# Will this change to a Trainium2 kernel pass its check?

The kernel runs 3 model parts in a row (gte, moonl, ernie) on the 8 cores of one Trainium2 chip. It is written with Tile and Bass and kept as a source tree under src/, which a build step joins into one file. The check builds it, runs it in the instruction-level simulator with the race detector on, and compares the outputs with a reference. The source before the change passes.

## The change

~~~diff
--- a/src/common/attention.py
+++ b/src/common/attention.py
@@ -27,6 +27,7 @@
             mix(n - 2)
         if i < len(ahead):
             score(ahead[i])
+        a.beside_pe(n)
     for n in (last - 1, last):
         pe.wait_ge(s.p, a.t0 + n + 1)
         mix(n)
@@ -48,6 +49,7 @@
             for out, cols in a.weights(h, i):
                 last = act.activation(out, a.bank_t(h, i)[:, cols], ACT.Exp, scale=a.scale)
             last.then_inc(s.p, 1)
+            a.beside_act(a.t * h + i)
 def dve(k, a):
     dve, s = k.nc.vector, k.s
     def maxima(n):
--- a/src/common/sems.py
+++ b/src/common/sems.py
@@ -7,7 +7,7 @@
     "zb", "nz", "ns", "nc", "nq", "ng", "nl", "nr", "nt", "no",
     "mtd", "op", "gt", "up", "ga", "hd", "dn", "pt", "su",
     "ro", "mt8", "mtp", "mtc", "lt", "la", "lx", "lz", "ltt", "rk", "rq", "qx", "lp", "kn", "ke", "qo_d", "qo_a", "ko", "rx", "y1", "y3",
-    "fh", "fg", "fa", "fd", "fp", "fs", "mz",
+    "fx", "fh", "fg", "fa", "fd", "fp", "fs", "mz",
     "kp", "kev_a", "kev_d", "ep", "er", "em", "ew", "en", "er3", "ex", "eh", "ed", "ef", "ey",
     "rwp", "rw", "rwa",
     "hi", "xa", "xx1", "xs1", "xps", "xp1_1", "xp1_2", "xp1_3", "l0", "xk", "xl", "xn", "xr", "xm", "xx2", "xp2_1", "xp2_2", "xp2_3", "l1", "l1b", "xf1", "xp3_1", "xp3_2", "xp3_3", "xo", "xh", "x2A", "xf", "sent",
--- a/src/ernie/attn.py
+++ b/src/ernie/attn.py
@@ -7,7 +7,6 @@
     return k.bank.f32(b, COLS * n).rearrange("p (t c) -> p t c", c=COLS)
 def pe(k):
     pe, e, s = k.nc.tensor, k.e, k.s
-    landed(k, pe, "vc")
     pe.wait_ge(s.er, 3)
     new = k.bank.f32(5, COLS)
     for j in range(SEQ):
@@ -32,6 +31,7 @@
     for t in range(NK):
         last = pe.matmul(k.bank.f32(4, COLS), k.c.ones[:], e.pT[:, t, :], start=t == 0, stop=t == NK - 1)
     last.then_inc(s.ep, 1)
+    landed(k, pe, "vc")
     for j in range(SEQ):
         k.fill(1)
         for t in range(NK):
--- a/src/ernie/keys.py
+++ b/src/ernie/keys.py
@@ -1,28 +1,29 @@
 from src.common.stream import landed
 GROUPS = [list(range(g, min(g + 4, 66))) for g in range(0, 66, 4)]
-EARLY, LATE = range(8), range(8, len(GROUPS))
-ON_DVE = (0, 2, 4, 6, 9, 12, 15)
+EARLY, BESIDE, LATE = range(5), range(5, 13), range(13, len(GROUPS))
+ON_DVE = (0, 2, 4, 13, 15)
 ON_ACT = tuple(g for g in range(len(GROUPS)) if g not in ON_DVE)
+HALF = 8
 def bank(k, g):
-    return k.bank.f32(((4, 5, 6, 7) if g in EARLY else (2, 3, 4, 7))[g % 4], 128 * len(GROUPS[g]))
-def copied(k, engine, g):
-    for sem, groups in ((k.s.kev_d, ON_DVE), (k.s.kev_a, ON_ACT)):
-        if g in groups:
-            engine.wait_ge(sem, groups.index(g) + 1)
-def gates(gate, s, part):
-    return [gate(sem, sum(g <= part[-1] for g in groups)) for sem, groups in ((s.kev_d, ON_DVE), (s.kev_a, ON_ACT))]
+    return k.bank.f32(3 if g in BESIDE else (4, 5, 6, 7)[g % 4] if g in EARLY else (2, 3, 4, 7)[g - LATE[0]], 128 * len(GROUPS[g]))
+def before(g):
+    return g - 1 if g in BESIDE[1:] else {EARLY[4]: EARLY[0], LATE[1]: BESIDE[-1]}.get(g)
+def gates(gate, s, n):
+    return [gate(sem, sum(g < n for g in groups)) for sem, groups in ((s.kev_d, ON_DVE), (s.kev_a, ON_ACT))]
 def pe(k, part):
     pe, e, s = k.nc.tensor, k.e, k.s
-    if part[0] == 0:
-        landed(k, pe, "kc")
-        pe.wait_ge(s.lx, 1)
-        pe.wait_ge(s.lz, 1)
-        pe.wait_ge(s.rw, 1)
-    if part[0] == LATE[0]:
-        landed(k, pe, "kc2")
     for g in part:
-        if g - 4 in (EARLY if g in EARLY else LATE):
-            copied(k, pe, g - 4)
+        if g == EARLY[0]:
+            landed(k, pe, "kc")
+            pe.wait_ge(s.lx, 1)
+            pe.wait_ge(s.lz, 1)
+            pe.wait_ge(s.rw, 1)
+        if g == HALF:
+            landed(k, pe, "kc2")
+        if before(g) is not None:
+            for sem, groups in ((s.kev_d, ON_DVE), (s.kev_a, ON_ACT)):
+                if before(g) in groups:
+                    pe.wait_ge(sem, groups.index(before(g)) + 1)
         for x, n in enumerate(GROUPS[g]):
             last = pe.matmul(bank(k, g)[:, 128 * x : 128 * x + 128], e.kc[:, n // 11, n % 11, :], k.c.id[:], start=True, stop=True)
         last.then_inc(s.kp, 1)
--- a/src/ernie/oproj.py
+++ b/src/ernie/oproj.py
@@ -16,7 +16,7 @@
             last = pe.matmul(out(k)[:, m, :], e.ewo[:, g, m * 128 : m * 128 + 128], e.emix[:, g::8], start=g == 0, stop=g == 7)
     last.then_inc(s.ep, 1)
     k.fill(48)
-    pe.wait_ge(s.nq, 7)
+    pe.wait_ge(s.nq, 8)
     for t in range(8):
         last = pe.matmul(k.bank.f32(5, 3), k.c.ones[:], e.esq2[:, t, :], start=t == 0, stop=t == 7)
     last.then_inc(s.ns, 1)
@@ -34,8 +34,8 @@
     act, e, s = k.nc.scalar, k.e, k.s
     act.wait_ge(s.ex, 3)
     act.activation(e.esq2[:], e.ex2[:], ACT.Square).then_inc(s.nq, 1)
-    act.wait_ge(s.ns, 10)
-    act_rstd(k, k.bank.f32(5, 3), 1024, k.c.eps[:, 1:2], 6, e.ers2[:])
+    act.wait_ge(s.ns, 11)
+    act_rstd(k, k.bank.f32(5, 3), 1024, k.c.eps[:, 1:2], 7, e.ers2[:])
 def dve(k):
     dve, e, s = k.nc.vector, k.e, k.s
     dve.wait_ge(s.ep, OUT)
@@ -47,8 +47,8 @@
     dve.wait_ge(s.ex, 3)
     dve.tensor_tensor(e.exg2[:], e.ex2[:], cast(col(k, "ernie_g_m"), 3), op=ALU.mult).then_inc(s.ng, 1)
     dve.tensor_copy(e.x2A[:, 0, :], e.ex2[:].rearrange("p t n -> p (t n)")).then_inc(s.ef, 1)
-    dve.wait_ge(s.ng, 7)
-    dve.wait_ge(s.nr, 7)
+    dve.wait_ge(s.ng, 8)
+    dve.wait_ge(s.nr, 8)
     dve.tensor_tensor(e.eh2[:], e.exg2[:], spread(e.ers2[:], 1, 8), op=ALU.mult).then_inc(s.no, 1)
 def dve_rows(k):
     dve, e, s = k.nc.vector, k.e, k.s
--- a/src/ernie/qkv.py
+++ b/src/ernie/qkv.py
@@ -7,11 +7,11 @@
     act, e, s = k.nc.scalar, k.e, k.s
     act.wait_ge(s.y3, 1)
     act.activation(e.esq[:], e.x6[:], ACT.Square).then_inc(s.nq, 1)
-    act.wait_ge(s.ns, 9)
-    act_rstd(k, k.bank.f32(7, 6), 1024, k.c.eps[:, 1:2], 5, e.ers[:])
+    act.wait_ge(s.ns, 10)
+    act_rstd(k, k.bank.f32(7, 6), 1024, k.c.eps[:, 1:2], 6, e.ers[:])
 def pe(k):
     pe, e, s = k.nc.tensor, k.e, k.s
-    pe.wait_ge(s.nq, 6)
+    pe.wait_ge(s.nq, 7)
     for t in range(8):
         last = pe.matmul(k.bank.f32(7, 6).rearrange("p (s n) -> p s n", s=2), k.c.ones[:], e.esq[:, :, t, :], start=t == 0, stop=t == 7)
     last.then_inc(s.ns, 1)
@@ -34,8 +34,8 @@
     dve, e, s = k.nc.vector, k.e, k.s
     dve.wait_ge(s.y3, 1)
     dve.tensor_tensor(e.exg[:], e.x6[:], spread(cast(col(k, "ernie_g_a"), 3), 1, 2), op=ALU.mult).then_inc(s.ng, 1)
-    dve.wait_ge(s.ng, 6)
-    dve.wait_ge(s.nr, 6)
+    dve.wait_ge(s.ng, 7)
+    dve.wait_ge(s.nr, 7)
     dve.tensor_tensor(e.eh6[:], e.exg[:], spread(e.ers[:].rearrange("p (s n) -> p s n", s=2), 2, 8), op=ALU.mult).then_inc(s.no, 1)
 def dve_turn(k):
     dve, e, s = k.nc.vector, k.e, k.s
--- a/src/gte/attn.py
+++ b/src/gte/attn.py
@@ -34,7 +34,8 @@
     def normal(h):
         return g.mix[:, :, 64 * h : 64 * h + 64], bank_v(h)[:, :, 0:64], bank_v(h)[:, :, 64], g.rc[:, h % 2, :]
     return SimpleNamespace(tiles=TILES, t=5, slots=2, m0=0, t0=0, h0=0, scores=scores, scores_t=scores_t, values=values, bank_m=bank_m, bank_t=bank_t,
-                           weights=lambda h, i: weights(g, h, i), scale=SCALE, mx=g.mx, diag=g.diag, normal=normal)
+                           weights=lambda h, i: weights(g, h, i), scale=SCALE, mx=g.mx, diag=g.diag, normal=normal,
+                           beside_pe=lambda n: None, beside_act=lambda n: None)
 def pe(k, a):
     k.nc.tensor.wait_ge(k.s.rp, 15)
     k.nc.tensor.wait_ge(k.s.vv, 3)
--- a/src/gte/oproj.py
+++ b/src/gte/oproj.py
@@ -11,7 +11,7 @@
     pe, g, s = k.nc.tensor, k.g, k.s
     landed(k, pe, "gwo")
     pe.wait_ge(s.pcd, 3)
-    warm.keep(k, 13, 5)
+    warm.keep(k, 6, 5)
     pe.wait_ge(s.xa, 2 * GOT)
     blocks = [(half, j) for half in range(2) for j in range(4)]
     for half, j in blocks:
@@ -32,7 +32,7 @@
     norms.ln_pe_mean(k, [(s.zb, 1, g.zb[:])], mean)
     warm.keep(k, 4, 5)
     norms.ln_pe_squares(k, 0, 0, g.sq[:], squares)
-    warm.keep(k, 13, 5)
+    warm.keep(k, 6, 5)
 def turned(k):
     return k.bank.bf(2, 480).rearrange("p (t n) -> p t n", t=6)
 def act(k):
--- a/src/gte/side.py
+++ b/src/gte/side.py
@@ -2,6 +2,7 @@
 from src.common.consts import col
 from src.common.exchange import GOT
 from src.common.isa import ALU
+from src.ernie import keys
 from src.gte.config import CFG, HIDDEN, SIDE
 COLS = 4 * SIDE
 RUN, PART, SUMS = 5, 4, 3
@@ -60,24 +61,25 @@
     k.nc.vector.wait_ge(k.s.su, SUMS + 3)
     norms.ln_dve_sum(k, k.g.x1F[:], received(k)[:, 2], k.g.zbS[:], k.g.zS[:])
 def sums(k):
-    return k.bank.f32(0, SIDE), k.bank.f32(0, SIDE, at=SIDE)
+    return k.bank.f32(2, SIDE), k.bank.f32(7, SIDE)
 def pe_mean(k):
-    k.nc.tensor.wait_ge(k.s.dg, 16)
+    k.nc.tensor.wait_ge(k.s.kev_a, len(keys.ON_ACT))
+    k.nc.tensor.wait_ge(k.s.kev_d, len(keys.ON_DVE))
     norms.ln_pe_mean(k, [(k.s.zb, 3, k.g.zbS[:])], sums(k)[0])
 def dve_center(k):
-    norms.ln_dve_center(k, 2, 1, k.g.zS[:], k.g.cS[:], sums(k)[0])
+    norms.ln_dve_center(k, 2, 3, k.g.zS[:], k.g.cS[:], sums(k)[0])
 def act_squares(k):
     norms.ln_act_squares(k, 2, k.g.cS[:], k.g.sqS[:])
 def pool_gain(k):
-    norms.ln_pool(k, 2, 1, k.g.cS[:], k.g.xgS[:], col(k, "gte_g_m"))
+    norms.ln_pool(k, 2, 3, k.g.cS[:], k.g.xgS[:], col(k, "gte_g_m"))
 def pe_squares(k):
-    norms.ln_pe_squares(k, 2, 1, k.g.sqS[:], sums(k)[1])
+    norms.ln_pe_squares(k, 2, 3, k.g.sqS[:], sums(k)[1])
 def act_rstd(k):
-    norms.ln_act_rstd(k, 2, 1, 768, k.g.rsS[:], sums(k)[1], k.c.eps[:, 0:1])
+    norms.ln_act_rstd(k, 2, 3, 768, k.g.rsS[:], sums(k)[1], k.c.eps[:, 0:1])
 def dve_out(k):
-    norms.ln_dve_out(k, 2, 1, k.g.cS[:], k.g.xgS[:], k.g.rsS[:], col(k, "gte_b_m"), ((k.g.y0S[:], slice(0, SIDE)),))
+    norms.ln_dve_out(k, 2, 3, k.g.cS[:], k.g.xgS[:], k.g.rsS[:], col(k, "gte_b_m"), ((k.g.y0S[:], slice(0, SIDE)),))
 def turned(k):
-    return k.bank.bf(6, 768, rows=(0, SIDE))
+    return k.bank.bf(3, 768, rows=(0, SIDE))
 def pe_rows(k):
     pe, s = k.nc.tensor, k.s
     pe.wait_ge(s.no, norms.Y0S)
--- a/src/moonl/attn.py
+++ b/src/moonl/attn.py
@@ -1,11 +1,12 @@
 from types import SimpleNamespace
 from src.common import attention, exchange
 from src.common.exchange import SENT
+from src.ernie import keys
 from src.moonl.config import BLOCKS, SCALE
 def describe(k):
     nc, m = k.nc, k.m
     def bank_m(n):
-        return k.bank.f32(n % 4, 128 * (n % 4 + 1))
+        return k.bank.f32(n % 3, 128 * (n % 4 + 1))
     def bank_t(h, b):
         return k.bank.f32(4 + b % 2, 512 - 128 * b)
     def scores(n):
@@ -30,8 +31,9 @@
         return last
     def normal(h):
         return m.mix[:, :, 64 * h : 64 * h + 64], bank_v(h)[:, :, 0:64], bank_v(h)[:, :, 64], m.mrc[:, h]
-    return SimpleNamespace(tiles=((0, 1, 2, 3), (4, 5, 6, 7)), t=4, slots=4, m0=8, t0=15, h0=3, scores=scores, scores_t=scores_t, values=values, bank_m=bank_m, bank_t=bank_t,
-                           weights=weights, scale=SCALE, mx=m.mmx, diag=m.mdiag, normal=normal)
+    return SimpleNamespace(tiles=((0, 1, 2, 3), (4, 5, 6, 7)), t=4, slots=3, m0=8, t0=15, h0=3, scores=scores, scores_t=scores_t, values=values, bank_m=bank_m, bank_t=bank_t,
+                           weights=weights, scale=SCALE, mx=m.mmx, diag=m.mdiag, normal=normal,
+                           beside_pe=lambda n: keys.pe(k, keys.BESIDE[n : n + 1]), beside_act=lambda n: keys.act(k, keys.BESIDE[n : n + 1]))
 def pe(k, a):
     pe, s = k.nc.tensor, k.s
     pe.wait_ge(s.ke, 2)
--- a/src/moonl/first.py
+++ b/src/moonl/first.py
@@ -1,10 +1,12 @@
 from src.common import exchange
+from src.common.consts import col
 from src.common.exchange import GOT
-from src.common.isa import ALU, BF, spread
-from src.common.norms import TABLES
+from src.common.isa import ALU, BF, cast, spread
+from src.common.norms import TABLES, rms_act, rms_pe
 from src.common.stream import landed
-from src.ernie import keys
+from src.gte import side
 from src.moonl.config import CFG, FIRST, HIDDEN
+from src.moonl.inp import x
 SLOT = (1, 0, 2, 3)
 OWN = SLOT.index(0)
 N = 8 * FIRST
@@ -17,14 +19,28 @@
     return k.bank.f32(6, 8 * COLS).rearrange("p (m b n) -> p b m n", m=8, b=len(SLOT))
 def columns(ap):
     return ap.rearrange("p (t n) -> p t n", t=8)
-def dve_copy(k):
-    k.nc.vector.tensor_copy(columns(residual(k)[:, OWN]), k.m.x2[:, :, 0:FIRST]).then_inc(k.s.fh, 1)
+def own(k):
+    return columns(residual(k)[:, OWN])
+def dve_residual(k, out):
+    dve = k.nc.vector
+    for a, b in ((0, 6), (6, 8)):
+        dve.tensor_tensor(own(k)[:, a:b], out[:, a:b, 0:FIRST], x(k, a, b - 1)[:, :, 0:FIRST], op=ALU.add).then_inc(k.s.fx, 1)
+def act_norm(k):
+    act, m, s = k.nc.scalar, k.m, k.s
+    act.wait_ge(s.fx, 2)
+    rms_act(k, 2, 1, own(k), columns(m.fsq[:]), m.frs[:], k.bank.f32(6, FIRST), 8, k.c.eps[:, 1:2])
+def pe_squares(k):
+    rms_pe(k, 2, 1, columns(k.m.fsq[:]), k.bank.f32(6, FIRST), range(8))
 def dve_norm(k):
-    m, s = k.m, k.s
-    k.nc.vector.tensor_tensor(normed(k)[:, OWN], m.xg2[:, :, 0:FIRST], spread(m.rs2[:, 0:FIRST], 1, 8), op=ALU.mult).then_inc(s.fh, 1)
+    dve, m, s = k.nc.vector, k.m, k.s
+    dve.wait_ge(s.fx, 2)
+    dve.tensor_tensor(columns(m.fxg[:]), own(k), cast(col(k, "moonl_g_m"), FIRST), op=ALU.mult).then_inc(s.ng, 1)
+    dve.wait_ge(s.ng, 4)
+    dve.wait_ge(s.nr, 4)
+    dve.tensor_tensor(normed(k)[:, OWN], columns(m.fxg[:]), spread(m.frs[:], 1, 8), op=ALU.mult).then_inc(s.fh, 1)
 def pool_send(k):
     m, s = k.m, k.s
-    k.nc.gpsimd.wait_ge(s.fh, 2)
+    k.nc.gpsimd.wait_ge(s.fh, 1)
     exchange.to_die(k, [(x, m.hF[:, SLOT.index(x)], m.hF[:, OWN], s.xf1) for x in range(1, 4)], s.sent)
 def pool_clear(k):
     k.nc.gpsimd.wait_ge(k.s.op, 1)
@@ -33,9 +49,7 @@
     pe, m, s = k.nc.tensor, k.m, k.s
     for name in ("mwg", "mwu", "mwd"):
         landed(k, pe, name)
-    pe.wait_ge(s.kev_a, len(keys.ON_ACT))
-    pe.wait_ge(s.kev_d, len(keys.ON_DVE))
-    pe.wait_ge(s.fh, 2)
+    pe.wait_ge(s.fh, 1)
     pe.wait_ge(s.xf1, 3 * GOT)
     for w, b in ((m.mwg, 4), (m.mwu, 5)):
         out = k.bank.f32(b, len(HIDDEN) * COLS).rearrange("p (f b n) -> p f b n", f=len(HIDDEN), b=len(SLOT))
@@ -43,6 +57,7 @@
             for t in range(8):
                 last = pe.matmul(out[:, f], w[:, t, first : first + 128], normed(k)[:, :, t, :], start=t == 0, stop=t == 7)
         last.then_inc(s.fg, 1)
+    side.pe_squares(k)
     pe.wait_ge(s.fa, 2)
     out = k.bank.f32(6, 8 * COLS).rearrange("p (m c) -> p m c", m=8)
     for f in range(len(HIDDEN)):
@@ -50,13 +65,16 @@
             last = pe.matmul(out[:, i], m.mwd[:, f, i * 128 : i * 128 + 128], m.fhid[:, f, :], start=f == 0 and i == 0, stop=f == len(HIDDEN) - 1 and i == 7)
         k.fill(1)
     last.then_inc(s.fd, 1)
-    k.fill(24)
+    k.fill(20)
+    side.pe_rows(k)
 def act(k):
     act, m, s = k.nc.scalar, k.m, k.s
     act.preload_act_table(CFG.FUNC)
+    side.act_squares(k)
     act.wait_ge(s.fg, 1)
     act.activation(m.fact[:], k.bank.f32(4, len(HIDDEN) * COLS), CFG.FUNC).then_inc(s.fa, 1)
     act.preload_act_table_set(TABLES)
+    side.act_rstd(k)
 def dve(k):
     dve, m, s = k.nc.vector, k.m, k.s
     dve.wait_ge(s.fg, 2)
@@ -68,6 +86,7 @@
         b = SLOT.index(x)
         dve.tensor_tensor(columns(m.fu[:, j]), columns(residual(k)[:, b]), down(k)[:, b], op=ALU.add).then_inc(s.fs, 1)
     flat = lambda ap: ap.rearrange("p j n -> p (j n)")
+    side.dve_out(k)
     for x in range(1, 4):
         dve.wait_ge(s.fs, x + 1)
         dve.wait_ge((s.xp3_1, s.xp3_2, s.xp3_3)[x - 1], 2 * GOT if x == 3 else GOT)
@@ -79,4 +98,5 @@
     two, three = SLOT.index(2), SLOT.index(3)
     exchange.to_die(k, [(1, m.frecv[:, 0], m.fpart[:, 0:2], s.xp3_1), (2, m.frecv[:, 1], m.fpart[:, two : three + 1], s.xp3_2),
                         (3, m.frecv[:, 2, 0], m.fpart[:, three], s.xp3_3), (3, m.frecv[:, 2, 1], m.fpart[:, two], s.xp3_3)], s.s_f2)
+    side.pool_rows(k)
 
--- a/src/moonl/oproj.py
+++ b/src/moonl/oproj.py
@@ -15,11 +15,7 @@
     landed(k, pe, "mwo")
     pe.wait_ge(s.dg, 16)
     pe.wait_ge(s.nm, 5)
-    keys.pe(k, keys.LATE[0:3])
-    side.pe_mean(k)
-    keys.pe(k, keys.LATE[3:6])
-    side.pe_squares(k)
-    keys.pe(k, keys.LATE[6:9])
+    keys.pe(k, keys.LATE)
     pe.wait_ge(s.xm, GOT)
     for r in range(8):
         last = pe.transpose(k.bank.bf(6, 512)[:, 64 * r : 64 * r + 64], m.mixR[:, r, :], k.c.id[:64, :64])
@@ -30,44 +26,34 @@
         for r in range(8):
             last = pe.matmul(out(k)[:, j, :], m.mwo[:, r, j * 128 : j * 128 + 128], m.mixT[:, r, :], start=r == 0, stop=r == 7)
     last.then_inc(s.op, 1)
-    warm.keep(k, 2, 5)
-    side.pe_rows(k)
-    rms_pe(k, 3, 1, m.sq2[:], k.bank.f32(1, 64), range(8))
-    warm.keep(k, 7, 5)
+    first.pe_squares(k)
+    rms_pe(k, 2, 2, m.sq2[:], k.bank.f32(1, 64), range(8))
+    side.pe_mean(k)
+    warm.keep(k, 4, 5)
 def act(k):
-    m = k.m
-    keys.act(k, keys.LATE[0:3])
-    side.act_squares(k)
-    keys.act(k, keys.LATE[3:6])
-    side.act_rstd(k)
-    keys.act(k, keys.LATE[6:9])
-    k.nc.scalar.wait_ge(k.s.mtd, 3)
-    k.nc.scalar.copy(m.mixT[:].rearrange("p r n -> p (r n)"), k.bank.bf(6, 512)).then_inc(k.s.mtd, 1)
-    k.nc.scalar.wait_ge(k.s.rx, 2)
-    rms_act(k, 3, 1, m.x2[:], m.sq2[:], m.rs2[:], k.bank.f32(1, 64), 8, k.c.eps[:, 1:2])
+    m, s = k.m, k.s
+    keys.act(k, keys.LATE)
+    k.nc.scalar.wait_ge(s.mtd, 3)
+    k.nc.scalar.copy(m.mixT[:].rearrange("p r n -> p (r n)"), k.bank.bf(6, 512)).then_inc(s.mtd, 1)
+    first.act_norm(k)
+    k.nc.scalar.wait_ge(s.rx, 2)
+    rms_act(k, 2, 2, m.x2[:], m.sq2[:], m.rs2[:], k.bank.f32(1, 64), 8, k.c.eps[:, 1:2])
 def dve(k):
     dve, m, s = k.nc.vector, k.m, k.s
+    keys.dve(k, keys.LATE)
     side.dve_total(k)
-    keys.dve(k, keys.LATE[0:3])
-    side.dve_center(k)
-    keys.dve(k, keys.LATE[3:6])
-    side.dve_out(k)
-    keys.dve(k, keys.LATE[6:9])
     dve.wait_ge(s.op, 2)
+    first.dve_residual(k, out(k))
     for a, b in ((0, 5), (6, 7)):
         dve.tensor_tensor(m.x2[:, a : b + 1], out(k)[:, a : b + 1], x(k, a, b), op=ALU.add).then_inc(s.rx, 1)
+    first.dve_norm(k)
     dve.wait_ge(s.rx, 2)
     dve.tensor_tensor(m.xg2[:], m.x2[:], cast(col(k, "moonl_g_m"), 64), op=ALU.mult).then_inc(s.ng, 1)
-    first.dve_copy(k)
-    dve.wait_ge(s.ng, 5)
-    dve.wait_ge(s.nr, 5)
-    first.dve_norm(k)
-    rms_dve(k, 3, 1, m.xg2[:], m.rs2[:], m.h2[:, 0])
-    side.dve_rows(k)
+    rms_dve(k, 2, 2, m.xg2[:], m.rs2[:], m.h2[:, 0])
+    side.dve_center(k)
 def pool(k):
+    first.pool_send(k)
     side.pool_gain(k)
-    first.pool_send(k)
     k.nc.gpsimd.wait_ge(k.s.no, H2)
     exchange.to_die(k, [(x, k.m.h2[:, x], k.m.h2[:, 0], k.s.xx2) for x in range(1, 4)], k.s.sent)
-    side.pool_rows(k)
 
--- a/src/moonl/plan.py
+++ b/src/moonl/plan.py
@@ -21,5 +21,6 @@
         **stack(ACT["mpart"][0], ACT["mrecv"][0], ("sq2", (P, 8, 64), BF)), **stack(ACT["mrecv"][0], ACT["y1T"][0], ("mixT", (P, 8, 64), BF))}
 FIRST = stack(BEYOND, BEYOND + 768 + 1536, ("hF", (P, 4, 36), F32), ("frecv", (P, 3, 2, 24), BF), ("fact", (P, 72), F32), ("fhid", (P, 6, 12), BF), ("fpart", (P, 4, 24), BF), ("fu", (P, 2, 24), F32))
 FIRST_END = FIRST["fu"][0] + 192
-PLAN = {**KEEP, **MLP, **OUT, **IN, **ATT, **ACT, **LATE, **FIRST}
+FIRST_NORM = stack(FIRST["fact"][0], FIRST["fhid"][0], ("fsq", (P, 24), BF), ("fxg", (P, 24), F32), ("frs", (P, 3), F32))
+PLAN = {**KEEP, **MLP, **OUT, **IN, **ATT, **ACT, **LATE, **FIRST, **FIRST_NORM}
 
--- a/src/schedule.py
+++ b/src/schedule.py
@@ -31,14 +31,14 @@
 from src.moonl import rows as m_rows
 def loads(k):
     s, gate = k.s, stream.gate
-    out_w, gate_up, keys, queries = m_loads.out_w(k), m_loads.gate_up_w(k), e_loads.keys(k), e_loads.queries(k)
+    out_w, gate_up, down_w, keys, queries = m_loads.out_w(k), m_loads.gate_up_w(k), m_loads.down_w(k), e_loads.keys(k), e_loads.queries(k)
     items = g_loads.own(k) + m_loads.queries(k)
     items += [gate(s.s_mix, 2 * SENT)] + m_loads.latent(k) + out_w[:1]
-    items += [gate(s.s_x1, 3 * SENT)] + out_w[1:] + gate_up[:4]
-    items += [gate(s.s_part, 3 * SENT), gate(s.gt, 4)] + gate_up[4:] + keys[:3]
-    items += [gate(s.s_lat, 4 * SENT), gate(s.up, 4)] + keys[3:] + [gate(s.mz, 1)] + m_loads.down_w(k) + e_loads.key_value_w(k)
-    items += [gate(s.s_mmix, SENT)] + e_keys.gates(gate, s, e_keys.EARLY) + queries[:2]
-    items += e_keys.gates(gate, s, e_keys.LATE) + queries[2:]
+    items += [gate(s.s_x1, 3 * SENT)] + out_w[1:] + gate_up[:6]
+    items += [gate(s.s_part, 3 * SENT), gate(s.gt, 4)] + gate_up[6:] + keys[:3] + [gate(s.mz, 1)] + down_w[:1]
+    items += [gate(s.s_lat, 4 * SENT), gate(s.up, 4)] + keys[3:] + down_w[1:] + e_loads.key_value_w(k)
+    items += e_keys.gates(gate, s, e_keys.HALF) + queries[:1]
+    items += [gate(s.s_mmix, SENT)] + queries[1:2] + e_keys.gates(gate, s, len(e_keys.GROUPS)) + queries[2:]
     last = [gate(s.vp, 4), gate(s.s_f2, 4 * SENT)] + e_loads.values(k) + e_loads.out_w(k)
     return items, last + e_loads.gate_w(k) + e_loads.up_w(k) + e_loads.down_w(k)
 def sp(k):
@@ -164,6 +164,7 @@
     m_oproj.dve(k)
     m_first.dve(k)
     e_qkv.dve(k)
+    g_side.dve_rows(k)
     m_mlp.dve_up(k, (0,))
     e_qkv.dve_turn(k)
     e_attn.dve(k)
~~~

## Review

The diff renumbers the arguments of the rms and ln helpers from src.common.norms and moves the side sums to other banks. This look asks how those helpers turn their index arguments into waits on the nq, ns, nr and ng counts.

~~~text
$ cat -n src/common/norms.py | sed -n '1,80p'
1	from src.common import warm
2	from src.common.isa import ACT, ALU, cast, spread
3	TABLES = "natural_log_exp_and_others"
4	X1M, X1S, X1, X1F, Y0, H, Y0S, H2, EH6, EH2 = range(1, 11)
5	def colsum(nc, out, ones, src, tiles, start=True, stop=True):
6	    for j, t in enumerate(tiles):
7	        last = nc.tensor.matmul(out, ones, src[:, t, :], start=start and j == 0, stop=stop and j == len(tiles) - 1)
8	    return last
9	def act_rstd(k, total, count, eps, n, rs):
10	    act, s = k.nc.scalar, k.s
11	    act.activation(rs, total, ACT.Ln, bias=eps, scale=1.0 / count).then_inc(s.nl, 1)
12	    act.wait_ge(s.nl, n + 1)
13	    act.activation(rs, rs, ACT.Exp, scale=-0.5).then_inc(s.nr, 1)
14	def ln_pe_mean(k, srcs, out):
15	    for j, (sem, count, view) in enumerate(srcs):
16	        k.nc.tensor.wait_ge(sem, count)
17	        last = colsum(k.nc, out, k.c.ones[:], view, range(view.shape[1]), j == 0, j == len(srcs) - 1)
18	    last.then_inc(k.s.ns, 1)
19	def ln_pe_squares(k, ln, rms, sq, out):
20	    k.nc.tensor.wait_ge(k.s.nq, ln + rms + 1)
21	    colsum(k.nc, out, k.c.ones[:], sq, range(sq.shape[1])).then_inc(k.s.ns, 1)
22	def ln_act_squares(k, ln, c, sq):
23	    k.nc.scalar.wait_ge(k.s.nc, ln + 1)
24	    k.nc.scalar.activation(sq, c, ACT.Square).then_inc(k.s.nq, 1)
25	def ln_act_rstd(k, ln, rms, count, rs, out, eps):
26	    k.nc.scalar.wait_ge(k.s.ns, 2 * ln + rms + 2)
27	    act_rstd(k, out, count, eps, ln + rms, rs)
28	def ln_pool(k, ln, rms, c, xg, gain):
29	    pool, s = k.nc.gpsimd, k.s
30	    pool.wait_ge(s.nc, ln + 1)
31	    pool.tensor_tensor(xg, c, cast(gain, c.shape[2]), op=ALU.mult).then_inc(s.ng, 1)
32	def ln_dve_sum(k, a, b, zb, z):
33	    k.nc.vector.tensor_tensor(zb, a, b, op=ALU.add).then_inc(k.s.zb, 1)
34	    k.nc.vector.tensor_tensor(z, a, b, op=ALU.add).then_inc(k.s.nz, 1)
35	def ln_dve_center(k, ln, rms, z, c, total):
36	    dve, s = k.nc.vector, k.s
37	    n = z.shape[1]
38	    dve.wait_ge(s.ns, 2 * ln + rms + 1)
39	    dve.wait_ge(s.nz, ln + 1)
40	    dve.scalar_tensor_tensor(c, spread(total, 1, n), -1.0 / (128 * n), z, op0=ALU.mult, op1=ALU.add).then_inc(s.nc, 1)
41	def ln_dve_out(k, ln, rms, c, xg, rs, bias, outs):
42	    dve, s = k.nc.vector, k.s
43	    dve.wait_ge(s.ng, ln + rms + 1)
44	    dve.wait_ge(s.nr, ln + rms + 1)
45	    dve.tensor_tensor(c, xg, spread(rs, 1, c.shape[1]), op=ALU.mult).then_inc(s.nt, 1)
46	    dve.wait_ge(s.nt, ln + 1)
47	    for out, cols in outs:
48	        dve.tensor_tensor(out, c[:, :, cols], cast(bias, out.shape[2]), op=ALU.add).then_inc(s.no, 1)
49	def rms_act(k, ln, rms, x, sq, rs, psum, tiles, eps):
50	    act, s = k.nc.scalar, k.s
51	    act.activation(sq, x, ACT.Square).then_inc(s.nq, 1)
52	    act.wait_ge(s.ns, 2 * ln + rms + 1)
53	    act_rstd(k, psum, 128 * tiles, eps, ln + rms, rs)
54	def rms_pe(k, ln, rms, sq, psum, tiles):
55	    nc, s = k.nc, k.s
56	    nc.tensor.wait_ge(s.nq, ln + rms + 1)
57	    colsum(nc, psum, k.c.ones[:], sq, tiles).then_inc(s.ns, 1)
58	def rms_dve(k, ln, rms, xg, rs, out):
59	    dve, s = k.nc.vector, k.s
60	    dve.wait_ge(s.ng, ln + rms + 1)
61	    dve.wait_ge(s.nr, ln + rms + 1)
62	    dve.tensor_tensor(out, xg, spread(rs, 1, xg.shape[1]), op=ALU.mult).then_inc(s.no, 1)
~~~

The helpers turn the indices into waits of 2*ln+rms+k on ns and ln+rms+1 on nq, nr and ng; line 4 fixes Y0S at 7 and H2 at 8 on s.no, while the diff moves side.dve_out behind rms_dve. This look asks what side.pe_rows, dve_rows and pool_rows wait for and read.

~~~text
$ cat -n src/gte/side.py | sed -n '40,100p'
40	def act_parts(k):
41	    act, g, s = k.nc.scalar, k.g, k.s
42	    act.wait_ge(s.dn, RUN)
43	    act.copy(g.partS[:].rearrange("p x (m n) -> p x m n", m=6), down(k)[:, 1:4])
44	    act.copy(g.ownS[:], down(k)[:, 0]).then_inc(s.pt, 1)
45	def pool_parts(k):
46	    g, s = k.g, k.s
47	    k.nc.gpsimd.wait_ge(s.pt, PART)
48	    exchange.to_die(k, [(x, g.psumS[:, x - 1], g.partS[:, x - 1], s.xps) for x in range(1, 4)], s.sent)
49	def received(k):
50	    return k.g.psumS[:].rearrange("p x (t n) -> p x t n", t=6)
51	def pool_sum(k):
52	    pool, g, s = k.nc.gpsimd, k.g, k.s
53	    pool.wait_ge(s.no, norms.X1F)
54	    pool.wait_ge(s.xps, 3 * GOT)
55	    for j, more in enumerate((g.ownS[:], received(k)[:, 0], received(k)[:, 1])):
56	        if j:
57	            pool.wait_ge(s.su, SUMS + j)
58	        pool.tensor_tensor(g.x1F[:], g.x1F[:], more, op=ALU.add).then_inc(s.su, 1)
59	def dve_total(k):
60	    k.nc.vector.wait_ge(k.s.su, SUMS + 3)
61	    norms.ln_dve_sum(k, k.g.x1F[:], received(k)[:, 2], k.g.zbS[:], k.g.zS[:])
62	def sums(k):
63	    return k.bank.f32(0, SIDE), k.bank.f32(0, SIDE, at=SIDE)
64	def pe_mean(k):
65	    k.nc.tensor.wait_ge(k.s.dg, 16)
66	    norms.ln_pe_mean(k, [(k.s.zb, 3, k.g.zbS[:])], sums(k)[0])
67	def dve_center(k):
68	    norms.ln_dve_center(k, 2, 1, k.g.zS[:], k.g.cS[:], sums(k)[0])
69	def act_squares(k):
70	    norms.ln_act_squares(k, 2, k.g.cS[:], k.g.sqS[:])
71	def pool_gain(k):
72	    norms.ln_pool(k, 2, 1, k.g.cS[:], k.g.xgS[:], col(k, "gte_g_m"))
73	def pe_squares(k):
74	    norms.ln_pe_squares(k, 2, 1, k.g.sqS[:], sums(k)[1])
75	def act_rstd(k):
76	    norms.ln_act_rstd(k, 2, 1, 768, k.g.rsS[:], sums(k)[1], k.c.eps[:, 0:1])
77	def dve_out(k):
78	    norms.ln_dve_out(k, 2, 1, k.g.cS[:], k.g.xgS[:], k.g.rsS[:], col(k, "gte_b_m"), ((k.g.y0S[:], slice(0, SIDE)),))
79	def turned(k):
80	    return k.bank.bf(6, 768, rows=(0, SIDE))
81	def pe_rows(k):
82	    pe, s = k.nc.tensor, k.s
83	    pe.wait_ge(s.no, norms.Y0S)
84	    for t in range(6):
85	        last = pe.transpose(turned(k)[:, t * 128 : t * 128 + 128], k.g.y0S[:, t, :], k.c.id[:])
86	    last.then_inc(s.rwp, 1)
87	def dve_rows(k):
88	    dve, g, s = k.nc.vector, k.g, k.s
89	    dve.wait_ge(s.rwp, 2)
90	    dve.tensor_copy(g.rows[64:80], turned(k)).then_inc(s.rw, 1)
91	    dve.wait_ge(s.rw, 2)
92	    dve.tensor_copy(g.land0[:, 0, :], g.rows[:]).then_inc(s.rw, 1)
93	def pool_rows(k):
94	    k.nc.gpsimd.wait_ge(k.s.rw, 2)
95	    exchange.to_first(k, [k.g.land0[64:80, r, :] for r in range(8)], k.g.rows[64:80], k.s.l0)
~~~

Line 4 of src/common/norms.py numbers the increments of s.no, and the diff reorders two of them. This look asks which lines of src/ name s.no or its constants, so that every increment and every wait is listed.

~~~text
$ grep -rnE 's\.no\b|norms\.(X1|Y0|H)|\b(Y0S|H2|EH6|EH2)\b|rms_dve\(|ln_dve_out\(' src
src/gte/side.py:19:    k.nc.tensor.wait_ge(k.s.no, norms.X1S)
src/gte/side.py:53:    pool.wait_ge(s.no, norms.X1F)
src/gte/side.py:78:    norms.ln_dve_out(k, 2, 1, k.g.cS[:], k.g.xgS[:], k.g.rsS[:], col(k, "gte_b_m"), ((k.g.y0S[:], slice(0, SIDE)),))
src/gte/side.py:83:    pe.wait_ge(s.no, norms.Y0S)
src/gte/mlp.py:15:    pe.wait_ge(s.no, norms.X1M)
src/gte/mlp.py:48:    dve.wait_ge(s.no, norms.X1)
src/gte/mlp.py:55:    norms.ln_dve_out(k, 1, 0, c, xg, g.rs[:, 0:MAIN], col(k, "gte_b_m"), ((g.y0M[:], slice(0, MAIN)),))
src/gte/rows.py:4:    pe.wait_ge(s.no, norms.Y0)
src/gte/oproj.py:57:    norms.ln_dve_out(k, 0, 0, g.c[:], g.xg[:], g.rs[:], col(k, "gte_b_a"), ((g.x1M[:, 0], main), (g.x1S[:, 0], side), (g.x1[:], main), (g.x1F[:], side)))
src/gte/oproj.py:61:    for n, t, arrived, sent in ((norms.X1M, g.x1M, s.xx1, s.s_x1), (norms.X1S, g.x1S, s.xs1, s.sent)):
src/gte/oproj.py:62:        k.nc.gpsimd.wait_ge(s.no, n)
src/ernie/qkv.py:3:from src.common.norms import EH6, act_rstd
src/ernie/qkv.py:21:    pe.wait_ge(s.no, EH6)
src/ernie/qkv.py:39:    dve.tensor_tensor(e.eh6[:], e.exg[:], spread(e.ers[:].rearrange("p (s n) -> p s n", s=2), 2, 8), op=ALU.mult).then_inc(s.no, 1)
src/ernie/oproj.py:5:from src.common.norms import EH2, act_rstd
src/ernie/oproj.py:24:    pe.wait_ge(s.no, EH2)
src/ernie/oproj.py:52:    dve.tensor_tensor(e.eh2[:], e.exg2[:], spread(e.ers2[:], 1, 8), op=ALU.mult).then_inc(s.no, 1)
src/moonl/proj.py:11:    pe.wait_ge(s.no, H)
src/moonl/mlp.py:8:    pe.wait_ge(s.no, norms.H2)
src/moonl/inp.py:11:    k.nc.scalar.wait_ge(k.s.no, Y0)
src/moonl/inp.py:25:    dve.wait_ge(s.no, Y0)
src/moonl/inp.py:30:    rms_dve(k, 2, 0, m.mxg[:], m.mrs[:], m.h[:])
src/moonl/oproj.py:5:from src.common.norms import H2, rms_act, rms_dve, rms_pe
src/moonl/oproj.py:65:    rms_dve(k, 3, 1, m.xg2[:], m.rs2[:], m.h2[:, 0])
src/moonl/oproj.py:70:    k.nc.gpsimd.wait_ge(k.s.no, H2)
src/common/norms.py:4:X1M, X1S, X1, X1F, Y0, H, Y0S, H2, EH6, EH2 = range(1, 11)
src/common/norms.py:41:def ln_dve_out(k, ln, rms, c, xg, rs, bias, outs):
src/common/norms.py:48:        dve.tensor_tensor(out, c[:, :, cols], cast(bias, out.shape[2]), op=ALU.add).then_inc(s.no, 1)
src/common/norms.py:58:def rms_dve(k, ln, rms, xg, rs, out):
src/common/norms.py:62:    dve.tensor_tensor(out, xg, spread(rs, 1, xg.shape[1]), op=ALU.mult).then_inc(s.no, 1)
~~~

side.pe_rows (lines 81-86) waits s.no at Y0S, 7, and then transposes y0S; the grep shows rms_dve and ln_dve_out as the s.no increments in question, with H2 waited for at src/moonl/mlp.py:8 and src/moonl/oproj.py:70. This look asks how the schedule orders first, mlp and rows on the pool engine.

~~~text
$ cat -n src/schedule.py | sed -n '30,109p'
30	from src.moonl import reorder as m_reorder
31	from src.moonl import rows as m_rows
32	def loads(k):
33	    s, gate = k.s, stream.gate
34	    out_w, gate_up, keys, queries = m_loads.out_w(k), m_loads.gate_up_w(k), e_loads.keys(k), e_loads.queries(k)
35	    items = g_loads.own(k) + m_loads.queries(k)
36	    items += [gate(s.s_mix, 2 * SENT)] + m_loads.latent(k) + out_w[:1]
37	    items += [gate(s.s_x1, 3 * SENT)] + out_w[1:] + gate_up[:4]
38	    items += [gate(s.s_part, 3 * SENT), gate(s.gt, 4)] + gate_up[4:] + keys[:3]
39	    items += [gate(s.s_lat, 4 * SENT), gate(s.up, 4)] + keys[3:] + [gate(s.mz, 1)] + m_loads.down_w(k) + e_loads.key_value_w(k)
40	    items += [gate(s.s_mmix, SENT)] + e_keys.gates(gate, s, e_keys.EARLY) + queries[:2]
41	    items += e_keys.gates(gate, s, e_keys.LATE) + queries[2:]
42	    last = [gate(s.vp, 4), gate(s.s_f2, 4 * SENT)] + e_loads.values(k) + e_loads.out_w(k)
43	    return items, last + e_loads.gate_w(k) + e_loads.up_w(k) + e_loads.down_w(k)
44	def sp(k):
45	    nc, s = k.nc, k.s
46	    first = g_loads.inputs(k) + g_loads.out_w(k) + g_loads.gate_w(k) + g_loads.up_w(k) + g_loads.down_w(k)
47	    sizes = []
48	    stream.issue(k, first, sizes, bound=None)
49	    k.pid = nc.sync.partition_id()
50	    rest, last = loads(k)
51	    k.at = stream.places(first + rest + last)
52	    stream.issue(k, rest, sizes)
53	    stream.issue(k, last, sizes, stream.CALM)
54	    nc.sync.wait_ge(s.rw, 3)
55	    nc.sync.wait_ge(s.l0, 2 * FIRST_GOT)
56	    nc.sync.nop().then_inc(s.done0, 1)
57	def pool(k):
58	    nc, s = k.nc, k.s
59	    consts.pool(k)
60	    g_qkv.pool_fill(k)
61	    g_qkv.pool(k, k.g.wkh, k.g.wk, "wk")
62	    g_turn.pool(k)
63	    g_qkv.pool(k, k.g.wqh, k.g.wq, "wq")
64	    exchange.hello(k)
65	    consts.pool_loads(k)
66	    attention.pool(k, k.ga)
67	    g_attn.pool(k)
68	    g_oproj.pool(k)
69	    m_reorder.pool(k)
70	    m_first.pool_clear(k)
71	    g_mlp.pool(k)
72	    m_inp.pool(k)
73	    m_proj.pool(k)
74	    m_lift.pool(k)
75	    g_rows.pool(k)
76	    g_side.pool_parts(k)
77	    attention.pool(k, k.ma)
78	    e_mlp.clear(k)
79	    g_side.pool_sum(k)
80	    m_attn.pool(k)
81	    m_oproj.pool(k)
82	    m_first.pool(k)
83	    e_oproj.pool(k)
84	    m_mlp.pool(k, (0, 1, 2))
85	    e_mlp.pool(k)
86	    m_rows.pool(k)
87	    m_rows.pool_done(k)
88	    for sem, sends in ((s.s_mpart, 3), (s.s_f2, 4), (s.sent, 20)):
89	        nc.gpsimd.wait_ge(sem, sends * SENT)
90	def pe(k):
91	    k.pid_pe = k.nc.tensor.partition_id()
92	    k.nc.tensor.wait_ge(k.s.ones, 1)
93	    warm.keep(k, 6, 7)
94	    g_turn.pe(k, (0, 1, 2))
95	    g_turn.pe_biases(k)
96	    g_qkv.pe(k, 0)
97	    g_turn.pe(k, (3, 4))
98	    g_turn.pe_tables(k)
99	    g_qkv.pe(k, 1)
100	    g_qkv.pe(k, 2)
101	    g_qkv.pe_values(k)
102	    g_attn.pe(k, k.ga)
103	    g_turn.pe_own(k)
104	    params.pe(k)
105	    g_oproj.pe(k)
106	    g_mlp.pe(k)
107	    m_inp.pe(k)
108	    m_proj.pe(k)
109	    g_rows.pe(k)
~~~

The grep for s.no pointed to src/moonl/mlp.py:8, where the tensor engine waits for H2. This look asks what that wait guards.

~~~text
$ cat -n src/moonl/mlp.py | sed -n '1,60p'
1	from src.common import exchange, mlp, norms
2	from src.common.exchange import GOT
3	from src.common.isa import ALU
4	from src.moonl.config import CFG
5	G0, D0, P0, U0 = 4, 5, 4, 6
6	def steps(k):
7	    pe, m, s = k.nc.tensor, k.m, k.s
8	    pe.wait_ge(s.no, norms.H2)
9	    pe.wait_ge(s.xx2, 3 * GOT)
10	    for g in range(len(CFG.GROUPS)):
11	        yield from mlp.up_steps(k, CFG, m.h2[:], m.mwg, m.mwu, g, G0)
12	    yield from mlp.down_steps(k, CFG, m.mhid, m.mwd, G0)
13	def act_up(k, groups, back=True):
14	    k.nc.scalar.preload_act_table(CFG.FUNC)
15	    for g in groups:
16	        mlp.up_act(k, CFG, k.m.mact, g, G0)
17	    if back:
18	        k.nc.scalar.preload_act_table_set(norms.TABLES)
19	def act_parts(k, runs):
20	    for j in runs:
21	        mlp.part_act(k, CFG, k.m.mpart, j, D0)
22	def dve_up(k, groups):
23	    for g in groups:
24	        mlp.up_dve(k, CFG, k.m.mact, k.m.mhid, g, G0)
25	def dve_sum(k, runs):
26	    m, s = k.m, k.s
27	    mlp.sum_dve(k, CFG, m.x2[:].rearrange("p t n -> p (t n)"), m.mrecv, m.mu[:], (s.xp2_1, s.xp2_2, s.xp2_3), D0, U0, runs)
28	def dve_last(k):
29	    dve, m, s = k.nc.vector, k.m, k.s
30	    x = CFG.ORDER[2]
31	    dve.wait_ge(s.su, U0 + 3)
32	    dve.wait_ge((s.xp2_1, s.xp2_2, s.xp2_3)[x - 1], GOT)
33	    dve.tensor_tensor(m.y1T[:].rearrange("p t n -> p (t n)"), m.mu[:], m.mrecv[:, x - 1], op=ALU.add).then_inc(s.y1, 1)
34	def pool(k, runs):
35	    m, s = k.m, k.s
36	    for j in runs:
37	        x = CFG.ORDER[j]
38	        k.nc.gpsimd.wait_ge(s.pt, P0 + j + 1)
39	        exchange.to_die(k, [(x, m.mrecv[:, x - 1], m.mpart[:, x - 1], (s.xp2_1, s.xp2_2, s.xp2_3)[x - 1])], s.s_mpart)
~~~

mlp.steps waits s.no at H2, 8, and xx2 at src/moonl/mlp.py:8-9, and the pool order is moonl oproj before first. Those lines did not show the vector order, nor the tensor order past line 109. This look reads on in src/schedule.py: does first.pe precede mlp.steps?

~~~text
$ cat -n src/schedule.py | sed -n '110,185p'
110	    g_side.pe_down(k)
111	    e_keys.pe(k, e_keys.EARLY)
112	    m_lift.pe(k)
113	    m_attn.pe(k, k.ma)
114	    m_oproj.pe(k)
115	    k.fill.give(m_mlp.steps(k))
116	    m_first.pe(k)
117	    e_qkv.pe(k)
118	    e_attn.pe(k)
119	    e_oproj.pe(k)
120	    e_mlp.pe(k)
121	    m_rows.pe(k)
122	    e_mlp.finish_pe(k)
123	def act(k):
124	    consts.act_loads(k)
125	    k.nc.scalar.preload_act_table_set("natural_log_exp_and_others")
126	    g_turn.act(k)
127	    g_qkv.act(k)
128	    attention.act(k, k.ga)
129	    g_turn.act_own(k)
130	    g_oproj.act(k)
131	    g_mlp.act(k)
132	    m_inp.act(k)
133	    m_proj.act(k)
134	    g_side.act_parts(k)
135	    e_keys.act(k, e_keys.EARLY)
136	    m_lift.act(k)
137	    attention.act(k, k.ma)
138	    m_oproj.act(k)
139	    m_first.act(k)
140	    e_qkv.act(k)
141	    m_mlp.act_up(k, (0,))
142	    e_attn.act(k)
143	    m_mlp.act_up(k, (1, 2))
144	    e_oproj.act(k)
145	    m_mlp.act_parts(k, (0, 1, 2))
146	    e_mlp.act(k)
147	    m_rows.act(k)
148	    e_mlp.finish_act(k)
149	def dve(k):
150	    k.pid_dve = k.nc.vector.partition_id()
151	    g_turn.dve(k)
152	    g_qkv.dve(k)
153	    attention.dve(k, k.ga)
154	    params.dve(k)
155	    g_oproj.dve(k)
156	    g_mlp.dve(k)
157	    m_inp.dve(k)
158	    g_side.dve_hidden(k)
159	    m_proj.dve(k)
160	    g_rows.dve(k)
161	    e_keys.dve(k, e_keys.EARLY)
162	    m_lift.dve(k)
163	    attention.dve(k, k.ma)
164	    m_oproj.dve(k)
165	    m_first.dve(k)
166	    e_qkv.dve(k)
167	    m_mlp.dve_up(k, (0,))
168	    e_qkv.dve_turn(k)
169	    e_attn.dve(k)
170	    e_attn.dve_mix(k)
171	    m_mlp.dve_up(k, (1, 2))
172	    e_oproj.dve(k)
173	    e_oproj.dve_rows(k)
174	    m_mlp.dve_sum(k, (0, 1))
175	    e_oproj.dve_all(k)
176	    m_mlp.dve_sum(k, (2,))
177	    m_mlp.dve_last(k)
178	    e_mlp.dve(k)
179	    m_rows.dve(k)
180	    m_rows.dve_land(k)
181	    e_mlp.finish_dve(k)
182	def run(tc, ins, outs):
183	    nc = tc.nc
184	    k = SimpleNamespace(tc=tc, nc=nc, ins=ins, outs=outs, s=sems.make(tc), bank=arena.Banks(nc), tables=consts.tables(nc), fill=fill.Fill())
185	    k.c, k.g, k.m, k.e = (arena.place(nc, p) for p in (consts.PLAN, g_plan.PLAN, m_plan.PLAN, e_plan.PLAN))
~~~

side.pe_rows now stands at the end of first.pe, after fill(20), and side.dve_out stands in first.dve after the first two fs additions. This look reads src/moonl/first.py before the change: which waits order those two calls, and where do the fd and fs increments stand?

~~~text
$ cat -n src/moonl/first.py | sed -n '1,80p'
1	from src.common import exchange
2	from src.common.exchange import GOT
3	from src.common.isa import ALU, BF, spread
4	from src.common.norms import TABLES
5	from src.common.stream import landed
6	from src.ernie import keys
7	from src.moonl.config import CFG, FIRST, HIDDEN
8	SLOT = (1, 0, 2, 3)
9	OWN = SLOT.index(0)
10	N = 8 * FIRST
11	COLS = len(SLOT) * FIRST
12	def normed(k):
13	    return k.m.hF[:, :, 0 : N // 2].bitcast(BF).rearrange("p b (t n) -> p b t n", t=8)
14	def residual(k):
15	    return k.m.hF[:, :, N // 2 : N // 2 + N]
16	def down(k):
17	    return k.bank.f32(6, 8 * COLS).rearrange("p (m b n) -> p b m n", m=8, b=len(SLOT))
18	def columns(ap):
19	    return ap.rearrange("p (t n) -> p t n", t=8)
20	def dve_copy(k):
21	    k.nc.vector.tensor_copy(columns(residual(k)[:, OWN]), k.m.x2[:, :, 0:FIRST]).then_inc(k.s.fh, 1)
22	def dve_norm(k):
23	    m, s = k.m, k.s
24	    k.nc.vector.tensor_tensor(normed(k)[:, OWN], m.xg2[:, :, 0:FIRST], spread(m.rs2[:, 0:FIRST], 1, 8), op=ALU.mult).then_inc(s.fh, 1)
25	def pool_send(k):
26	    m, s = k.m, k.s
27	    k.nc.gpsimd.wait_ge(s.fh, 2)
28	    exchange.to_die(k, [(x, m.hF[:, SLOT.index(x)], m.hF[:, OWN], s.xf1) for x in range(1, 4)], s.sent)
29	def pool_clear(k):
30	    k.nc.gpsimd.wait_ge(k.s.op, 1)
31	    k.nc.gpsimd.memset(k.m.mwd[:, 5], 0.0).then_inc(k.s.mz, 1)
32	def pe(k):
33	    pe, m, s = k.nc.tensor, k.m, k.s
34	    for name in ("mwg", "mwu", "mwd"):
35	        landed(k, pe, name)
36	    pe.wait_ge(s.kev_a, len(keys.ON_ACT))
37	    pe.wait_ge(s.kev_d, len(keys.ON_DVE))
38	    pe.wait_ge(s.fh, 2)
39	    pe.wait_ge(s.xf1, 3 * GOT)
40	    for w, b in ((m.mwg, 4), (m.mwu, 5)):
41	        out = k.bank.f32(b, len(HIDDEN) * COLS).rearrange("p (f b n) -> p f b n", f=len(HIDDEN), b=len(SLOT))
42	        for f, first in enumerate(HIDDEN):
43	            for t in range(8):
44	                last = pe.matmul(out[:, f], w[:, t, first : first + 128], normed(k)[:, :, t, :], start=t == 0, stop=t == 7)
45	        last.then_inc(s.fg, 1)
46	    pe.wait_ge(s.fa, 2)
47	    out = k.bank.f32(6, 8 * COLS).rearrange("p (m c) -> p m c", m=8)
48	    for f in range(len(HIDDEN)):
49	        for i in range(8):
50	            last = pe.matmul(out[:, i], m.mwd[:, f, i * 128 : i * 128 + 128], m.fhid[:, f, :], start=f == 0 and i == 0, stop=f == len(HIDDEN) - 1 and i == 7)
51	        k.fill(1)
52	    last.then_inc(s.fd, 1)
53	    k.fill(24)
54	def act(k):
55	    act, m, s = k.nc.scalar, k.m, k.s
56	    act.preload_act_table(CFG.FUNC)
57	    act.wait_ge(s.fg, 1)
58	    act.activation(m.fact[:], k.bank.f32(4, len(HIDDEN) * COLS), CFG.FUNC).then_inc(s.fa, 1)
59	    act.preload_act_table_set(TABLES)
60	def dve(k):
61	    dve, m, s = k.nc.vector, k.m, k.s
62	    dve.wait_ge(s.fg, 2)
63	    dve.wait_ge(s.fa, 1)
64	    dve.tensor_tensor(m.fhid[:].rearrange("p f c -> p (f c)"), m.fact[:], k.bank.f32(5, len(HIDDEN) * COLS), op=ALU.mult).then_inc(s.fa, 1)
65	    dve.wait_ge(s.fd, 1)
66	    dve.tensor_copy(m.fpart[:].rearrange("p b (m n) -> p b m n", m=8), down(k)).then_inc(s.fp, 1)
67	    for j, x in enumerate((0, 1)):
68	        b = SLOT.index(x)
69	        dve.tensor_tensor(columns(m.fu[:, j]), columns(residual(k)[:, b]), down(k)[:, b], op=ALU.add).then_inc(s.fs, 1)
70	    flat = lambda ap: ap.rearrange("p j n -> p (j n)")
71	    for x in range(1, 4):
72	        dve.wait_ge(s.fs, x + 1)
73	        dve.wait_ge((s.xp3_1, s.xp3_2, s.xp3_3)[x - 1], 2 * GOT if x == 3 else GOT)
74	        out = k.e.x6[:].rearrange("p j t n -> p (j t n)") if x == 3 else flat(m.fu[:])
75	        dve.tensor_tensor(out, flat(m.fu[:]), flat(m.frecv[:, x - 1]), op=ALU.add).then_inc(s.y3 if x == 3 else s.fs, 1)
76	def pool(k):
77	    m, s = k.m, k.s
78	    k.nc.gpsimd.wait_ge(s.fp, 1)
79	    two, three = SLOT.index(2), SLOT.index(3)
80	    exchange.to_die(k, [(1, m.frecv[:, 0], m.fpart[:, 0:2], s.xp3_1), (2, m.frecv[:, 1], m.fpart[:, two : three + 1], s.xp3_2),
~~~

The tensor order is k.fill.give(m_mlp.steps(k)) at line 115, then first.pe, whose line 51 calls k.fill(1) before the fd increment at line 52, for which first.dve waits at line 65. Open hazards: this cycle, pe_rows, bank 3, load gates, byte overlap of fsq. Does the fill step the given generator at once?

~~~text
$ grep -rnE 'class Fill|def |give|next\(|self\.|return|for |if ' src/common/fill.py
1:def run(steps):
2:    for _ in steps:
4:def some(steps, n):
5:    for _ in range(n):
6:        next(steps)
7:class Fill:
8:    def __init__(self):
9:        self.give(iter(()))
10:    def give(self, steps):
11:        self.steps, self.taken = steps, 0
12:    def __call__(self, n):
13:        for _ in range(n):
14:            self.taken += next(self.steps, self) is not self
15:    def beat(self, i, every):
17:    def to(self, n):
18:        self(n - self.taken)
19:    def rest(self):
20:        run(self.steps)
~~~

From the beside hooks in the diff, bank 3, the key groups and slots=3 meet in attention. This look reads src/common/attention.py: what guards the reuse of a bank_m slot against the vector maxima?

~~~text
$ cat -n src/common/attention.py | sed -n '1,80p'
1	from src.common.isa import ACT, ALU, AX, cast
2	def pe(k, a):
3	    pe, s = k.nc.tensor, k.s
4	    def score(n):
5	        if n >= a.slots:
6	            pe.wait_ge(s.rd, a.m0 + n - a.slots + 1)
7	        a.scores(n).then_inc(s.sm, 1)
8	    def mix(n):
9	        h, i = divmod(n, a.t)
10	        if i == 0 and h >= 2:
11	            pe.wait_ge(s.nm, a.h0 + h - 1)
12	        last = a.values(h, i)
13	        if i == a.t - 1:
14	            last.then_inc(s.pv, 1)
15	    for n in a.tiles[0]:
16	        score(n)
17	    last = len(a.tiles) * a.t - 1
18	    for n in range(last + 1):
19	        h, i = divmod(n, a.t)
20	        ahead = a.tiles[h + 1] if h + 1 < len(a.tiles) else ()
21	        if n >= 2:
22	            pe.wait_ge(s.p, a.t0 + n - 1)
23	        if i == 0:
24	            pe.wait_ge(s.dg, a.m0 + a.tiles[h][-1] + 1)
25	        a.scores_t(h, i).then_inc(s.st, 1)
26	        if n >= 2:
27	            mix(n - 2)
28	        if i < len(ahead):
29	            score(ahead[i])
30	    for n in (last - 1, last):
31	        pe.wait_ge(s.p, a.t0 + n + 1)
32	        mix(n)
33	def pool(k, a):
34	    pool, s = k.nc.gpsimd, k.s
35	    for n in range(a.tiles[-1][-1] + 1):
36	        rows = a.bank_m(n).shape[0]
37	        if rows < 128:
38	            pool.wait_ge(s.dg, a.m0 + n)
39	        pool.wait_ge(s.rd, a.m0 + n + 1)
40	        pool.tensor_scalar(a.diag[:rows, n, :rows], k.c.id[:rows, :rows], a.mx[:rows, n : n + 1], -1.0, op0=ALU.mult, op1=ALU.mult).then_inc(s.dg, 1)
41	def act(k, a):
42	    act, s = k.nc.scalar, k.s
43	    for h in range(len(a.tiles)):
44	        if h >= 2:
45	            act.wait_ge(s.pv, a.h0 + h - 1)
46	        for i in range(a.t):
47	            act.wait_ge(s.st, a.t0 + a.t * h + i + 1)
48	            for out, cols in a.weights(h, i):
49	                last = act.activation(out, a.bank_t(h, i)[:, cols], ACT.Exp, scale=a.scale)
50	            last.then_inc(s.p, 1)
51	def dve(k, a):
52	    dve, s = k.nc.vector, k.s
53	    def maxima(n):
54	        ps = a.bank_m(n)
55	        rows = ps.shape[0]
56	        dve.wait_ge(s.sm, a.m0 + n + 1)
57	        dve.tensor_reduce(a.mx[:rows, n : n + 1], ps, axis=AX.X, op=ALU.max).then_inc(s.rd, 1)
58	    def normal(h):
59	        out, mixed, sums, recip = a.normal(h)
60	        dve.wait_ge(s.pv, a.h0 + h + 1)
61	        dve.reciprocal(recip, sums).then_inc(s.ls, 1)
62	        dve.wait_ge(s.ls, a.h0 + h + 1)
63	        dve.tensor_tensor(out, mixed, cast(recip, mixed.shape[-1]), op=ALU.mult).then_inc(s.nm, 1)
64	    for h, tiles in enumerate(a.tiles):
65	        for n in tiles:
66	            maxima(n)
67	        if h >= 2:
68	            normal(h - 2)
69	    for h in range(max(0, len(a.tiles) - 2), len(a.tiles)):
70	        normal(h)
~~~

The diff adds fx, renumbers LATE and drops the kev waits of first.pe. This look reads src/moonl/oproj.py before the change: what stands between the sixth and eighth s.no increments?

~~~text
$ cat -n src/moonl/oproj.py | sed -n '1,74p'
1	from src.common import exchange, warm
2	from src.common.consts import col
3	from src.common.exchange import GOT
4	from src.common.isa import ALU, cast
5	from src.common.norms import H2, rms_act, rms_dve, rms_pe
6	from src.common.stream import landed
7	from src.ernie import keys
8	from src.gte import side
9	from src.moonl import first
10	from src.moonl.inp import x
11	def out(k):
12	    return k.bank.f32(0, 512).rearrange("p (t n) -> p t n", t=8)
13	def pe(k):
14	    pe, m, s = k.nc.tensor, k.m, k.s
15	    landed(k, pe, "mwo")
16	    pe.wait_ge(s.dg, 16)
17	    pe.wait_ge(s.nm, 5)
18	    keys.pe(k, keys.LATE[0:3])
19	    side.pe_mean(k)
20	    keys.pe(k, keys.LATE[3:6])
21	    side.pe_squares(k)
22	    keys.pe(k, keys.LATE[6:9])
23	    pe.wait_ge(s.xm, GOT)
24	    for r in range(8):
25	        last = pe.transpose(k.bank.bf(6, 512)[:, 64 * r : 64 * r + 64], m.mixR[:, r, :], k.c.id[:64, :64])
26	    last.then_inc(s.mtd, 1)
27	    warm.keep(k, 2, 5)
28	    pe.wait_ge(s.mtd, 4)
29	    for j in range(8):
30	        for r in range(8):
31	            last = pe.matmul(out(k)[:, j, :], m.mwo[:, r, j * 128 : j * 128 + 128], m.mixT[:, r, :], start=r == 0, stop=r == 7)
32	    last.then_inc(s.op, 1)
33	    warm.keep(k, 2, 5)
34	    side.pe_rows(k)
35	    rms_pe(k, 3, 1, m.sq2[:], k.bank.f32(1, 64), range(8))
36	    warm.keep(k, 7, 5)
37	def act(k):
38	    m = k.m
39	    keys.act(k, keys.LATE[0:3])
40	    side.act_squares(k)
41	    keys.act(k, keys.LATE[3:6])
42	    side.act_rstd(k)
43	    keys.act(k, keys.LATE[6:9])
44	    k.nc.scalar.wait_ge(k.s.mtd, 3)
45	    k.nc.scalar.copy(m.mixT[:].rearrange("p r n -> p (r n)"), k.bank.bf(6, 512)).then_inc(k.s.mtd, 1)
46	    k.nc.scalar.wait_ge(k.s.rx, 2)
47	    rms_act(k, 3, 1, m.x2[:], m.sq2[:], m.rs2[:], k.bank.f32(1, 64), 8, k.c.eps[:, 1:2])
48	def dve(k):
49	    dve, m, s = k.nc.vector, k.m, k.s
50	    side.dve_total(k)
51	    keys.dve(k, keys.LATE[0:3])
52	    side.dve_center(k)
53	    keys.dve(k, keys.LATE[3:6])
54	    side.dve_out(k)
55	    keys.dve(k, keys.LATE[6:9])
56	    dve.wait_ge(s.op, 2)
57	    for a, b in ((0, 5), (6, 7)):
58	        dve.tensor_tensor(m.x2[:, a : b + 1], out(k)[:, a : b + 1], x(k, a, b), op=ALU.add).then_inc(s.rx, 1)
59	    dve.wait_ge(s.rx, 2)
60	    dve.tensor_tensor(m.xg2[:], m.x2[:], cast(col(k, "moonl_g_m"), 64), op=ALU.mult).then_inc(s.ng, 1)
61	    first.dve_copy(k)
62	    dve.wait_ge(s.ng, 5)
63	    dve.wait_ge(s.nr, 5)
64	    first.dve_norm(k)
65	    rms_dve(k, 3, 1, m.xg2[:], m.rs2[:], m.h2[:, 0])
66	    side.dve_rows(k)
67	def pool(k):
68	    side.pool_gain(k)
69	    first.pool_send(k)
70	    k.nc.gpsimd.wait_ge(k.s.no, H2)
71	    exchange.to_die(k, [(x, k.m.h2[:, x], k.m.h2[:, 0], k.s.xx2) for x in range(1, 4)], k.s.sent)
72	    side.pool_rows(k)
~~~

The fill calls next on the given generator at once (lines 12-14). At lines 62-63 the vector engine waits for ng 5 and nr 5 before first.dve_norm. The cycle hangs on whether any other fill or any other s.fd increment intervenes. This look asks for all fill calls, HIDDEN and the fd sites in src/.

~~~text
$ grep -rnE 'k\.fill|s\.fd\b|HIDDEN =|FIRST =|s\.fx\b' src
src/gte/config.py:6:HIDDEN = [128 * f for f in range(6)]
src/ernie/attn.py:18:            k.fill(1)
src/ernie/attn.py:22:    k.fill(6)
src/ernie/attn.py:25:    k.fill(4)
src/ernie/attn.py:30:    k.fill(5)
src/ernie/attn.py:36:        k.fill(1)
src/ernie/attn.py:40:    k.fill.to(96)
src/ernie/qkv.py:18:    k.fill(6)
src/ernie/qkv.py:27:            k.fill.beat(t, 5)
src/ernie/qkv.py:29:    k.fill(3)
src/ernie/qkv.py:32:    k.fill(2)
src/ernie/oproj.py:18:    k.fill(48)
src/ernie/oproj.py:23:    k.fill(24)
src/ernie/oproj.py:28:    k.fill.rest()
src/moonl/first.py:51:        k.fill(1)
src/moonl/first.py:52:    last.then_inc(s.fd, 1)
src/moonl/first.py:53:    k.fill(24)
src/moonl/first.py:65:    dve.wait_ge(s.fd, 1)
src/moonl/config.py:4:HIDDEN = [128 * f for f in range(5)] + [576]
src/moonl/config.py:6:FIRST = 3
src/moonl/plan.py:22:FIRST = stack(BEYOND, BEYOND + 768 + 1536, ("hF", (P, 4, 36), F32), ("frecv", (P, 3, 2, 24), BF), ("fact", (P, 72), F32), ("fhid", (P, 6, 12), BF), ("fpart", (P, 4, 24), BF), ("fu", (P, 2, 24), F32))
src/schedule.py:115:    k.fill.give(m_mlp.steps(k))
~~~

The diff moves key groups 5 to 12 onto bank 3 inside attention and drops bank_m from bank 3, with before(g) as guard. This look reads src/ernie/keys.py: how do keys.act and keys.dve wait for each group?

~~~text
$ cat -n src/ernie/keys.py | sed -n '1,50p'
1	from src.common.stream import landed
2	GROUPS = [list(range(g, min(g + 4, 66))) for g in range(0, 66, 4)]
3	EARLY, LATE = range(8), range(8, len(GROUPS))
4	ON_DVE = (0, 2, 4, 6, 9, 12, 15)
5	ON_ACT = tuple(g for g in range(len(GROUPS)) if g not in ON_DVE)
6	def bank(k, g):
7	    return k.bank.f32(((4, 5, 6, 7) if g in EARLY else (2, 3, 4, 7))[g % 4], 128 * len(GROUPS[g]))
8	def copied(k, engine, g):
9	    for sem, groups in ((k.s.kev_d, ON_DVE), (k.s.kev_a, ON_ACT)):
10	        if g in groups:
11	            engine.wait_ge(sem, groups.index(g) + 1)
12	def gates(gate, s, part):
13	    return [gate(sem, sum(g <= part[-1] for g in groups)) for sem, groups in ((s.kev_d, ON_DVE), (s.kev_a, ON_ACT))]
14	def pe(k, part):
15	    pe, e, s = k.nc.tensor, k.e, k.s
16	    if part[0] == 0:
17	        landed(k, pe, "kc")
18	        pe.wait_ge(s.lx, 1)
19	        pe.wait_ge(s.lz, 1)
20	        pe.wait_ge(s.rw, 1)
21	    if part[0] == LATE[0]:
22	        landed(k, pe, "kc2")
23	    for g in part:
24	        if g - 4 in (EARLY if g in EARLY else LATE):
25	            copied(k, pe, g - 4)
26	        for x, n in enumerate(GROUPS[g]):
27	            last = pe.matmul(bank(k, g)[:, 128 * x : 128 * x + 128], e.kc[:, n // 11, n % 11, :], k.c.id[:], start=True, stop=True)
28	        last.then_inc(s.kp, 1)
29	def take(k, engine, copy, sem, groups, part):
30	    for g in part:
31	        if g in groups:
32	            engine.wait_ge(k.s.kp, g + 1)
33	            first = GROUPS[g][0]
34	            copy(k.e.kT[:, first : first + len(GROUPS[g])].rearrange("p t n -> p (t n)"), bank(k, g)).then_inc(sem, 1)
35	def act(k, part):
36	    take(k, k.nc.scalar, k.nc.scalar.copy, k.s.kev_a, ON_ACT, part)
37	def dve(k, part):
38	    take(k, k.nc.vector, k.nc.vector.tensor_copy, k.s.kev_d, ON_DVE, part)
~~~

The grep shows fd incremented at src/moonl/first.py:52 alone, behind fill(1) at line 51; keys.py counts copies per group, with no vector group inside BESIDE. Closed: the s.no order gives a cycle. Left open: byte placement, bank 3 readers, load gates.

## Verdict

1. The change moves side.dve_out from before rms_dve in src/moonl/oproj.py into first.dve, after the first two fs additions. src/common/norms.py:4 stays at Y0S = 7, H2 = 8. 2. Before, dve_out made the seventh s.no increment and rms_dve the eighth (oproj.py:54 and 65). Now rms_dve makes the seventh and dve_out the eighth. 3. The wait for 8 at src/moonl/mlp.py:8 opens mlp.steps. schedule.py:115 gives that generator to the fill, and first.pe follows. fill.py:12-14 calls next at once, so first.py:51, after the first eight down matmuls, puts the wait on the tensor engine ahead of the fd increment at line 52. 4. The vector engine waits for fd at line 65 before reaching dve_out. So fd waits for s.no 8, and s.no 8 waits for fd. The gpsimd wait at oproj.py:70 hangs on the same increment, holding back h2 and first.pool. 5. pe_rows (side.py:83) would accept 7, before y0S is written, but stands after the fd increment in first.pe, so it is not reached. 6. The ng, nr, nq and ns counts agree with the new order: rms 4 and 5, side 6 on ng, nr and nq; ns 6, 7, 8, 9. 7. Open: byte overlap of fsq, fxg and frs, readers of bank 3, load gates; likely less weighty than the cycle.

Forecast: deadlock.

## The check

~~~text
tile_stack_gte_moonl_ernie.py: 46 modules, 2100 lines
E   concourse.bass_interp.DeadlockException: Deadlock detected!
Core 7 deadlocked waiting for Sem229 (s_f2), sem=0 is_ge 64 in I-449
Core 7 deadlocked waiting for Sem138 (no), sem=7 is_ge 8 in I-3931
Core 7 deadlocked waiting for Sem173 (fd), sem=0 is_ge 1 in I-10618
Core 7 deadlocked waiting for Sem138 (no), sem=7 is_ge 8 in I-9304
Core 7 deadlocked waiting for Sem168 (y3), sem=0 is_ge 1 in I-10328
(cores stuck: [0, 1, 2, 3, 4, 5, 6, 7]; every core's waits and its program are in check.log)
1 failed
~~~

## Finding the cause

The check ended in a deadlock of the run: s.no stands at 7 with two waits for 8, and fd at 0 with a wait for 1. This look asks what check.log gives for those waits.

~~~text
$ grep -rnE 'I-3931|I-10618|I-9304|I-10328|I-449\b' check.log
17: Core 7 deadlocked waiting for Sem229 (s_f2), sem=0 is_ge 64 in instruction I-449
18: Core 7 deadlocked waiting for Sem138 (no), sem=7 is_ge 8 in instruction I-3931
19: Core 7 deadlocked waiting for Sem173 (fd), sem=0 is_ge 1 in instruction I-10618
20: Core 7 deadlocked waiting for Sem138 (no), sem=7 is_ge 8 in instruction I-9304
21: Core 7 deadlocked waiting for Sem168 (y3), sem=0 is_ge 1 in instruction I-10328
10599: Core 6 deadlocked waiting for Sem229 (s_f2), sem=0 is_ge 64 in instruction I-449
10600: Core 6 deadlocked waiting for Sem138 (no), sem=7 is_ge 8 in instruction I-3931
10601: Core 6 deadlocked waiting for Sem173 (fd), sem=0 is_ge 1 in instruction I-10618
10602: Core 6 deadlocked waiting for Sem138 (no), sem=7 is_ge 8 in instruction I-9304
10603: Core 6 deadlocked waiting for Sem168 (y3), sem=0 is_ge 1 in instruction I-10328
10824: Core 5 deadlocked waiting for Sem229 (s_f2), sem=0 is_ge 64 in instruction I-449
10825: Core 5 deadlocked waiting for Sem138 (no), sem=7 is_ge 8 in instruction I-3931
10826: Core 5 deadlocked waiting for Sem173 (fd), sem=0 is_ge 1 in instruction I-10618
10827: Core 5 deadlocked waiting for Sem138 (no), sem=7 is_ge 8 in instruction I-9304
10828: Core 5 deadlocked waiting for Sem168 (y3), sem=0 is_ge 1 in instruction I-10328
11561: Core 0 deadlocked waiting for Sem229 (s_f2), sem=0 is_ge 64 in instruction I-449
11562: Core 0 deadlocked waiting for Sem138 (no), sem=7 is_ge 8 in instruction I-3931
11563: Core 0 deadlocked waiting for Sem173 (fd), sem=0 is_ge 1 in instruction I-10618
11564: Core 0 deadlocked waiting for Sem138 (no), sem=7 is_ge 8 in instruction I-9304
11565: Core 0 deadlocked waiting for Sem168 (y3), sem=0 is_ge 1 in instruction I-10328
12969: Core 4 deadlocked waiting for Sem229 (s_f2), sem=0 is_ge 64 in instruction I-449
12970: Core 4 deadlocked waiting for Sem138 (no), sem=7 is_ge 8 in instruction I-3931
12971: Core 4 deadlocked waiting for Sem173 (fd), sem=0 is_ge 1 in instruction I-10618
12972: Core 4 deadlocked waiting for Sem138 (no), sem=7 is_ge 8 in instruction I-9304
12973: Core 4 deadlocked waiting for Sem168 (y3), sem=0 is_ge 1 in instruction I-10328
13109: Core 2 deadlocked waiting for Sem229 (s_f2), sem=0 is_ge 64 in instruction I-449
13110: Core 2 deadlocked waiting for Sem138 (no), sem=7 is_ge 8 in instruction I-3931
13111: Core 2 deadlocked waiting for Sem173 (fd), sem=0 is_ge 1 in instruction I-10618
13112: Core 2 deadlocked waiting for Sem138 (no), sem=7 is_ge 8 in instruction I-9304
13113: Core 2 deadlocked waiting for Sem168 (y3), sem=0 is_ge 1 in instruction I-10328
(80 lines in all)
~~~

From the fd wait named in the output, this look reads src/moonl/first.py as changed: do fill(1), the fd increment, side.dve_out and side.pe_rows stand in the order that the diff shows?

~~~text
$ cat -n src/moonl/first.py | sed -n '48,102p'
48	def pe(k):
49	    pe, m, s = k.nc.tensor, k.m, k.s
50	    for name in ("mwg", "mwu", "mwd"):
51	        landed(k, pe, name)
52	    pe.wait_ge(s.fh, 1)
53	    pe.wait_ge(s.xf1, 3 * GOT)
54	    for w, b in ((m.mwg, 4), (m.mwu, 5)):
55	        out = k.bank.f32(b, len(HIDDEN) * COLS).rearrange("p (f b n) -> p f b n", f=len(HIDDEN), b=len(SLOT))
56	        for f, first in enumerate(HIDDEN):
57	            for t in range(8):
58	                last = pe.matmul(out[:, f], w[:, t, first : first + 128], normed(k)[:, :, t, :], start=t == 0, stop=t == 7)
59	        last.then_inc(s.fg, 1)
60	    side.pe_squares(k)
61	    pe.wait_ge(s.fa, 2)
62	    out = k.bank.f32(6, 8 * COLS).rearrange("p (m c) -> p m c", m=8)
63	    for f in range(len(HIDDEN)):
64	        for i in range(8):
65	            last = pe.matmul(out[:, i], m.mwd[:, f, i * 128 : i * 128 + 128], m.fhid[:, f, :], start=f == 0 and i == 0, stop=f == len(HIDDEN) - 1 and i == 7)
66	        k.fill(1)
67	    last.then_inc(s.fd, 1)
68	    k.fill(20)
69	    side.pe_rows(k)
70	def act(k):
71	    act, m, s = k.nc.scalar, k.m, k.s
72	    act.preload_act_table(CFG.FUNC)
73	    side.act_squares(k)
74	    act.wait_ge(s.fg, 1)
75	    act.activation(m.fact[:], k.bank.f32(4, len(HIDDEN) * COLS), CFG.FUNC).then_inc(s.fa, 1)
76	    act.preload_act_table_set(TABLES)
77	    side.act_rstd(k)
78	def dve(k):
79	    dve, m, s = k.nc.vector, k.m, k.s
80	    dve.wait_ge(s.fg, 2)
81	    dve.wait_ge(s.fa, 1)
82	    dve.tensor_tensor(m.fhid[:].rearrange("p f c -> p (f c)"), m.fact[:], k.bank.f32(5, len(HIDDEN) * COLS), op=ALU.mult).then_inc(s.fa, 1)
83	    dve.wait_ge(s.fd, 1)
84	    dve.tensor_copy(m.fpart[:].rearrange("p b (m n) -> p b m n", m=8), down(k)).then_inc(s.fp, 1)
85	    for j, x in enumerate((0, 1)):
86	        b = SLOT.index(x)
87	        dve.tensor_tensor(columns(m.fu[:, j]), columns(residual(k)[:, b]), down(k)[:, b], op=ALU.add).then_inc(s.fs, 1)
88	    flat = lambda ap: ap.rearrange("p j n -> p (j n)")
89	    side.dve_out(k)
90	    for x in range(1, 4):
91	        dve.wait_ge(s.fs, x + 1)
92	        dve.wait_ge((s.xp3_1, s.xp3_2, s.xp3_3)[x - 1], 2 * GOT if x == 3 else GOT)
93	        out = k.e.x6[:].rearrange("p j t n -> p (j t n)") if x == 3 else flat(m.fu[:])
94	        dve.tensor_tensor(out, flat(m.fu[:]), flat(m.frecv[:, x - 1]), op=ALU.add).then_inc(s.y3 if x == 3 else s.fs, 1)
95	def pool(k):
96	    m, s = k.m, k.s
97	    k.nc.gpsimd.wait_ge(s.fp, 1)
98	    two, three = SLOT.index(2), SLOT.index(3)
99	    exchange.to_die(k, [(1, m.frecv[:, 0], m.fpart[:, 0:2], s.xp3_1), (2, m.frecv[:, 1], m.fpart[:, two : three + 1], s.xp3_2),
100	                        (3, m.frecv[:, 2, 0], m.fpart[:, three], s.xp3_3), (3, m.frecv[:, 2, 1], m.fpart[:, two], s.xp3_3)], s.s_f2)
101	    side.pool_rows(k)
~~~

The printed lines of check.log name no engine: I-3931 and I-9304 wait for s.no 8, I-10618 waits for fd 1; first.py as changed has the order of the diff. Does renumbering the two constants in src/common/norms.py let the kernel pass?

The output shows s.no at 7 with two waits for 8, and fd at 0. In the changed src/moonl/first.py, k.fill(1) at line 66 steps mlp.steps, whose first wait (src/moonl/mlp.py:8) asks s.no for H2, which src/common/norms.py:4 sets to 8. It stands on the tensor engine ahead of the fd increment at line 67. The change moved side.dve_out to line 89, behind the vector wait for fd at line 83 and behind rms_dve, so rms_dve now makes increment 7 and dve_out increment 8. fd and s.no thus wait on each other. The gpsimd send of h2 waits for 8 as well. With the old numbers side.pe_rows would also accept 7, before y0S is written. The reorder left the numbers in norms.py:4 as they were.

~~~diff
--- a/src/common/norms.py
+++ b/src/common/norms.py
@@ -1,7 +1,7 @@
 from src.common import warm
 from src.common.isa import ACT, ALU, cast, spread
 TABLES = "natural_log_exp_and_others"
-X1M, X1S, X1, X1F, Y0, H, Y0S, H2, EH6, EH2 = range(1, 11)
+X1M, X1S, X1, X1F, Y0, H, H2, Y0S, EH6, EH2 = range(1, 11)
 def colsum(nc, out, ones, src, tiles, start=True, stop=True):
     for j, t in enumerate(tiles):
         last = nc.tensor.matmul(out, ones, src[:, t, :], start=start and j == 0, stop=stop and j == len(tiles) - 1)
~~~

The kernel likely passes: H2 becomes 7, which rms_dve meets before first.dve, so the fill and the gpsimd send proceed, and pe_rows waits for 8, the write of y0S. Bank 3, the load gates and the placement of fsq, fxg and frs remain unproved.

~~~text
tile_stack_gte_moonl_ernie.py: 46 modules, 2100 lines
Relative error of output 0 in the simulator: 3.686e-03
Relative error of output 1 in the simulator: 6.474e-03
Relative error of output 2 in the simulator: 8.267e-03
1 passed
~~~

## Why

The change moved side.dve_out from src/moonl/oproj.py into first.dve, behind the vector engine's wait for fd, so rms_dve came to make increment 7 of s.no and dve_out increment 8. src/common/norms.py:4 still gave H2 as 8. In first.pe, k.fill(1) steps mlp.steps, which puts the wait for H2 on the tensor engine ahead of the fd increment. Thus fd and s.no waited on each other: the failed run shows no=7 waiting for 8 and fd=0 waiting for 1. Swapping H2 and Y0S, with no other edit, passed. The runs do not separate the tensor wait from the gpsimd wait for H2. Before the change and in the version that passed, H2 and Y0S matched the positions of their increments in the vector engine's order; in the failing version they did not.

Read before the verdict: src/common/norms.py:1-80, src/gte/side.py:40-100, src/schedule.py:30-109, src/moonl/mlp.py:1-60, src/schedule.py:110-185, src/moonl/first.py:1-80, src/common/attention.py:1-80, src/moonl/oproj.py:1-74, src/ernie/keys.py:1-50.
